# Will this change to a Trainium2 kernel pass its check?

The kernel runs 3 model parts in a row (wavlm, owsm, tinymoe) on the 8 cores of one Trainium2 chip. It is written with Tile and Bass and kept as a source tree under src/, which a build step joins into one file. The check builds it, runs it in the instruction-level simulator with the race detector on, and compares the outputs with a reference. The source before the change passes.

## The change

~~~diff
--- a/src/owsm/attend.py
+++ b/src/owsm/attend.py
@@ -41,7 +41,7 @@
                     probT=lambda n=n: t.fresh(f"probT{n % 3}")[:],
                     mix=lambda probT, h=h, i=i: mix(probT, h, i),
                     divide=True,
-                    on_act=n % 2 == 1,
+                    on_act=n % 3 > 0,
                 )
             )
     return out
--- a/src/schedule.py
+++ b/src/schedule.py
@@ -96,7 +96,11 @@
     f1.give_tokens()
     prepared = o_prep.prepare(cx, o)
     step(prepared, 8)
-    finish(f1.ups(0), zero)
+    finish(f1.ups(0))
+    for n in (2, 3, 3):
+        step(zero)
+        warm(cx, 6, n)
+    finish(zero)
     use(cx, "gelu")
     f1.activate(0)
     f0 = w_ffn.make_ffn(cx, w, 0, ((1, 2), (6, 7)), (2, 3))
--- a/src/tinymoe/qkv.py
+++ b/src/tinymoe/qkv.py
@@ -20,9 +20,11 @@
     nc.vector.tensor_tensor(t.t0[:], parts, t.cos[:], ALU.mult)
     for s in range(2):
         nc.vector.tensor_tensor(t.t1[:, :, s, :], parts[:, :, 1 - s, :], t.sin[:, :, s, :], ALU.mult)
-    for copy in range(2):
-        out = t.rot[:, :, copy, :].rearrange("b j (s e) -> b j s e", s=2)
-        nc.vector.tensor_tensor(out, t.t0[:], t.t1[:], ALU.add)
+    out = t.rot[:].rearrange("b j c (s e) -> b j c s e", s=2)
+    for s in range(2):
+        twice = [SEQ, 4, 2, HALF]
+        lo, hi = (x[:, :, s, :].unsqueeze(2).to_broadcast(twice) for x in (t.t0[:], t.t1[:]))
+        nc.vector.tensor_tensor(out[:, :, :, s, :], lo, hi, ALU.add)
     nc.scalar.copy(t.vnew[:], ps[:, 4 * HD :])
     spread_heads(cx, t)
 def spread_heads(cx, t):
~~~

## Review

The diff changes three places: the engine choice on_act in src/owsm/attend.py, the finish and warm order in src/schedule.py, and the rotary add in src/tinymoe/qkv.py. This read opens src/schedule.py around its hunk: what work stands before and after the changed lines?

~~~text
$ cat -n src/schedule.py | sed -n '56,125p'
56	def wavlm(cx, w, o, t):
57	    warm(cx, 7, 15)
58	    w_load.clear(cx, w)
59	    w_load.load_inputs(cx, w)
60	    w_load.load_vectors(cx, w)
61	    use(cx, "exp")
62	    w_load.spread_bias(cx, w)
63	    w_load.load_own(cx, w)
64	    w_load.load_weights(cx, w)
65	    o_load.load_first(cx, o)
66	    o_load.load_qkv(cx, o)
67	    w_load.load_rows(cx, w)
68	    o_load.load_vectors(cx, o)
69	    t_load.load_vectors(cx, t)
70	    o_prep.clear(cx, o)
71	    w_load.turn_tokens(cx, w)
72	    w.pack.turn(7)
73	    w_qkv.two_heads(cx, w)
74	    w_qkv.third_head(cx, w)
75	    attention = w_attend.attend(cx, w)
76	    step(attention)
77	    w_qkv.values(cx, w)
78	    finish(attention)
79	    w_attend.send_mix(cx, w)
80	    w_load.turn_own(cx, w)
81	    warm(cx, 7, 10)
82	    cx.stream.after(w_attend.take_mix(cx, w))
83	    w_load.load_down(cx, w, 0, 2)
84	    one, zero = w_out.out_proj(cx, w, 1, 3, 4, 6), w_out.out_proj(cx, w, 0, 1, 2)
85	    step(one, 3)
86	    warm(cx, 6, 1)
87	    step(one)
88	    step(zero)
89	    step(one)
90	    step(zero)
91	    for bank, pack in zip((5, 6, 7), (o.vec, o.tapvec, t.vec)):
92	        pack.turn(bank)
93	    warm(cx, 2, 2)
94	    finish(one)
95	    f1 = w_ffn.make_ffn(cx, w, 1, ((0, 5), (6, 7)), (4, 3))
96	    f1.give_tokens()
97	    prepared = o_prep.prepare(cx, o)
98	    step(prepared, 8)
99	    finish(f1.ups(0), zero)
100	    use(cx, "gelu")
101	    f1.activate(0)
102	    f0 = w_ffn.make_ffn(cx, w, 0, ((1, 2), (6, 7)), (2, 3))
103	    f0.give_tokens()
104	    ups = f1.ups(1)
105	    step(ups)
106	    cx.stream.after(cx.last_mm)
107	    w_load.load_down(cx, w, 2, 3)
108	    o_load.load_wo(cx, o)
109	    o_load.load_wout(cx, o, 0)
110	    finish(ups, f0.ups(0))
111	    f1.activate(1)
112	    f0.activate(0)
113	    finish(f1.downs(1))
114	    f1.give_sums()
115	    finish(prepared, t_load.tables(cx, t))
116	    o_load.spread_bias(cx, o)
117	    finish(f1.downs(0), f0.ups(1))
118	    f0.activate(1)
119	    use(cx, "exp")
120	    downs = f0.downs(1, each=18)
121	    last = w_ffn.last_norm(cx, w, 1, f1, 0)
122	    step(last)
123	    cx.stream.after(cx.last_mm)
124	    o_load.load_wout(cx, o, 1)
125	    weave(last, downs)
~~~

The lines show that warm(cx, 6, n) would now run between f1.ups(0) and f1.activate(0) (lines 99 to 101), while f1 is made with bank pairs (0, 5) and (6, 7) and zero with 1 and 2. This grep asks where warm, step, finish, weave, make_ffn and out_proj are defined, and who else calls warm.

~~~text
$ grep -rnE 'def (warm|step|finish|weave|make_ffn|out_proj|ups|activate|spread_heads|prepare)\b|warm\(|on_act|t\.rot|rot=|rot\b.*=|\.fresh\(|def fresh' src
src/tinymoe/plan.py:19:        rot=([SEQ, 4, 2, HD], BF),
src/tinymoe/attend.py:13:    warm(cx, 7, 3)
src/tinymoe/qkv.py:24:        out = t.rot[:, :, copy, :].rearrange("b j (s e) -> b j s e", s=2)
src/tinymoe/qkv.py:28:def spread_heads(cx, t):
src/tinymoe/qkv.py:31:    flat = t.rot[:].rearrange("b j s e -> b j (s e)")
src/wavlm/plan.py:46:    keep(t, "x", [t.fresh(f"x{i}_") for i in range(QT)])
src/wavlm/ffn.py:6:def make_ffn(cx, t, b, up_banks, down_banks):
src/wavlm/out_proj.py:5:def out_proj(cx, t, b, bank, norm_bank, warm_bank=None):
src/wavlm/out_proj.py:10:        warm(cx, warm_bank, 3)
src/wavlm/attend.py:38:                    prob=lambda n=n: t.fresh(f"prob{n % 3}"),
src/wavlm/attend.py:39:                    probT=lambda n=n: t.fresh(f"probT{n % 3}")[:],
src/wavlm/attend.py:41:                    on_act=n % 2 == 1,
src/schedule.py:57:    warm(cx, 7, 15)
src/schedule.py:81:    warm(cx, 7, 10)
src/schedule.py:86:    warm(cx, 6, 1)
src/schedule.py:93:    warm(cx, 2, 2)
src/schedule.py:134:    warm(cx, 3, 9)
src/schedule.py:152:    warm(cx, 0, 9)
src/schedule.py:198:    warm(cx, 7, 10)
src/common/pair_ffn.py:33:    def ups(self, side, each=24):
src/common/pair_ffn.py:42:    def activate(self, side):
src/common/pair_ffn.py:63:    def finish(self):
src/common/norm.py:17:        return self.plan.fresh(self.name + part)
src/common/arena.py:55:    def fresh(self, name):
src/common/arena.py:60:        self.__dict__[name] = self.fresh(name)
src/common/weave.py:3:def step(stage, chunks=1):
src/common/weave.py:6:def finish(*stages):
src/common/weave.py:10:def weave(main, *fillers):
src/common/weave.py:19:def warm(cx, bank, n):
src/common/attention.py:16:    on_act: bool = False
src/common/attention.py:42:    (cx.nc.scalar.copy if s.on_act else cx.nc.vector.tensor_copy)(s.t, src)
src/owsm/mlp.py:8:def make_ffn(cx, t, up_banks, down_banks):
src/owsm/prepare.py:11:def prepare(cx, t):
src/owsm/attend.py:40:                    prob=lambda n=n: t.fresh(f"prob{n % 3}"),
src/owsm/attend.py:41:                    probT=lambda n=n: t.fresh(f"probT{n % 3}")[:],
src/owsm/attend.py:44:                    on_act=n % 2 == 1,
~~~

The grep showed finish, step and warm in src/common/weave.py (lines 3 to 19) and the on_act reader at src/common/attention.py line 42. This read follows line 42: which pipeline stages does an attention step have, and what does the copy choice alter?

~~~text
$ cat -n src/common/attention.py | sed -n '1,75p'
1	from dataclasses import dataclass, field
2	from typing import Any, Callable
3	from src.common.hw import ACT, ALU, AX, BF, P
4	from src.common.mm import mm, transpose_tiles
5	AHEAD = 3
6	@dataclass
7	class Strip:
8	    q: Any
9	    k: Any
10	    bias: Any
11	    negmax: Any
12	    total: Any
13	    prob: Callable
14	    probT: Callable
15	    mix: Callable
16	    on_act: bool = False
17	    divide: bool = False
18	    ps: Any = field(default=None)
19	    p: Any = field(default=None)
20	    t: Any = field(default=None)
21	def score(cx, s, bank):
22	    s.ps = cx.arena.bank(bank, "score")[:, 0 : s.k.shape[1]]
23	    mm(cx, s.ps, s.q, s.k, start=True)
24	    mm(cx, s.ps, cx.consts.flip[:], s.bias, stop=True)
25	def maxima(cx, s):
26	    cx.nc.vector.tensor_reduce(s.negmax, s.ps, AX.X, ALU.max, negate=True)
27	def exponentials(cx, s):
28	    s.p = s.prob()
29	    cx.nc.scalar.activation(s.p[:], s.ps, ACT.Exp, bias=s.negmax, scale=1.0, accum_out=s.total)
30	def divide(cx, s):
31	    if s.divide:
32	        cx.nc.vector.reciprocal(s.total, s.total)
33	        cx.nc.vector.tensor_scalar(s.p[:], s.p[:], s.total, None, ALU.mult)
34	def turn(cx, s, bank):
35	    tiles = s.k.shape[1] // P
36	    s.ps = cx.arena.bank(bank, "probT_ps", BF)
37	    transpose_tiles(cx, [s.ps[:, c * P : (c + 1) * P] for c in range(tiles)], [s.p[:, c * P : (c + 1) * P] for c in range(tiles)])
38	def take(cx, s):
39	    tiles = s.k.shape[1] // P
40	    s.t = s.probT()
41	    src = s.ps[:, 0 : tiles * P].rearrange("p (c q) -> p c q", c=tiles)
42	    (cx.nc.scalar.copy if s.on_act else cx.nc.vector.tensor_copy)(s.t, src)
43	def soften(cx, strips, score_banks, turn_banks):
44	    n = len(strips)
45	    banks = len(score_banks)
46	    for i in range(min(AHEAD, n)):
47	        score(cx, strips[i], score_banks[i % banks])
48	    maxima(cx, strips[0])
49	    if n > 1:
50	        maxima(cx, strips[1])
51	    exponentials(cx, strips[0])
52	    for i in range(n + 2):
53	        if i < n:
54	            divide(cx, strips[i])
55	        if i + 2 < n:
56	            maxima(cx, strips[i + 2])
57	        if i + 1 < n:
58	            exponentials(cx, strips[i + 1])
59	        yield
60	        if i < n:
61	            turn(cx, strips[i], turn_banks[i % len(turn_banks)])
62	        if 1 <= i <= n:
63	            take(cx, strips[i - 1])
64	        if i + AHEAD < n:
65	            score(cx, strips[i + AHEAD], score_banks[(i + AHEAD) % banks])
66	        if i >= 2:
67	            strips[i - 2].mix(strips[i - 2].t)
~~~

The grep also pointed to src/tinymoe/qkv.py line 28, where spread_heads takes t.rot, the tile that the changed add writes. This read asks which instructions read rot, and whether the split of the last axis is the same in the old and the new form.

~~~text
$ cat -n src/tinymoe/qkv.py | sed -n '1,60p'
1	from concourse import bass
2	from src.common.hw import ALU, BF, P
3	from src.common.mm import mm, over, transpose_tiles
4	from src.common.norm import column_sums, inverse_root
5	from src.tinymoe.config import D, GROUP, HALF, HD, PAIRS, PAST, QW, REPEAT, ROWS, SEEN, SEQ, W
6	def norm_input(cx, t, x):
7	    nc = cx.nc
8	    nc.vector.tensor_tensor(t.sq[:], x, x, ALU.mult)
9	    ps = cx.arena.bank(0, "t_squares")[:, 0:SEQ]
10	    column_sums(cx, ps, [t.sq[:, k, :] for k in REPEAT])
11	    inverse_root(cx, t.r[:], ps, D, cx.consts.eps[:, 1:2])
12	    nc.vector.tensor_tensor(t.h[:], x, over(t.r[:], SEEN), ALU.mult)
13	    cx.exchange.from_root("t_x", *(x[:].rearrange("p k n -> p (k n)") for x in (t.hroot, t.h)))
14	def project_new(cx, t):
15	    nc = cx.nc
16	    ps = cx.arena.bank(1, "t_qkv")[0:SEQ, 0:W]
17	    for k in range(SEEN):
18	        mm(cx, ps, t.hroot[:, k, :], t.w[:, k, :], start=k == 0, stop=k == SEEN - 1)
19	    parts = ps[:, 0 : 4 * HD].rearrange("b (j s e) -> b j s e", j=4, s=2)
20	    nc.vector.tensor_tensor(t.t0[:], parts, t.cos[:], ALU.mult)
21	    for s in range(2):
22	        nc.vector.tensor_tensor(t.t1[:, :, s, :], parts[:, :, 1 - s, :], t.sin[:, :, s, :], ALU.mult)
23	    for copy in range(2):
24	        out = t.rot[:, :, copy, :].rearrange("b j (s e) -> b j s e", s=2)
25	        nc.vector.tensor_tensor(out, t.t0[:], t.t1[:], ALU.add)
26	    nc.scalar.copy(t.vnew[:], ps[:, 4 * HD :])
27	    spread_heads(cx, t)
28	def spread_heads(cx, t):
29	    nc = cx.nc
30	    ps = cx.arena.bank(2, "t_rotT", BF)
31	    flat = t.rot[:].rearrange("b j s e -> b j (s e)")
32	    transpose_tiles(cx, [ps[:, j * SEQ : (j + 1) * SEQ] for j in range(4)], [flat[:, j, :] for j in range(4)])
33	    heads = ps[:, 0 : 4 * SEQ].rearrange("p (j n s) -> p n j s", j=4, s=2)
34	    for half in range(2):
35	        rows = slice(64 * half, 64 * half + 64)
36	        src = heads[rows, :, 0:GROUP, half]
37	        dst = t.qz[rows, :, :]
38	        dst = bass.AP(dst.tensor, dst.offset + GROUP * half, [list(dst.ap[0]), [ROWS + 2 * GROUP, PAIRS], [1, GROUP]])
39	        nc.vector.tensor_copy(dst, src)
40	        nc.vector.tensor_copy(t.keysT[rows, :, PAST : PAST + 1], heads[rows, :, GROUP : GROUP + 1, half])
~~~

Those lines show soften is a generator whose take runs one turn later, the engine being the only thing on_act alters, and rot is read by spread_heads at line 31. The hazards are warm in bank 6 over f1.ups, the out_proj order, the ACT order and the broadcast access patterns. This read of src/common/weave.py asks what step, finish and warm really do.

~~~text
$ cat -n src/common/weave.py | sed -n '1,45p'
1	from src.common.hw import P
2	from src.common.mm import mm
3	def step(stage, chunks=1):
4	    for _ in range(chunks):
5	        next(stage, None)
6	def finish(*stages):
7	    for stage in stages:
8	        for _ in stage:
9	            pass
10	def weave(main, *fillers):
11	    queue = list(fillers)
12	    for _ in main:
13	        while queue:
14	            try:
15	                next(queue[0])
16	                break
17	            except StopIteration:
18	                queue.pop(0)
19	def warm(cx, bank, n):
20	    ps = cx.arena.bank(bank, "warm")
21	    z = cx.consts.zeros
22	    for _ in range(n):
23	        mm(cx, ps[:], z[:, 0:P], z[:], start=True, stop=True)
~~~

The grep for definitions also pointed to src/wavlm/out_proj.py line 5, where zero comes from and where an own warm stands at line 10. This read asks how many chunks zero has left at line 99, and which banks it takes.

~~~text
$ cat -n src/wavlm/out_proj.py | sed -n '1,50p'
1	from src.common.mm import add_tiles, bias_rows, mm
2	from src.common.norm import layer_norm
3	from src.common.weave import warm
4	from src.wavlm.config import D, KT, OWN, PART
5	def out_proj(cx, t, b, bank, norm_bank, warm_bank=None):
6	    ps = cx.arena.bank(bank, "w_y")[:, 0 : KT * OWN].rearrange("p (m n) -> p m n", m=KT)
7	    bias_rows(cx, ps, t.bo_rows, 0, KT, OWN)
8	    add_tiles(cx, ps, t.ownT[:, :, b * OWN : (b + 1) * OWN])
9	    if warm_bank is not None:
10	        warm(cx, warm_bank, 3)
11	    for j in range(4):
12	        at = OWN * b + PART * j
13	        for m in range(KT):
14	            mm(cx, ps[:, m], t.wo2[:, j, m * 128 : (m + 1) * 128], t.mixT2[:, :, at : at + PART])
15	        if j % 2:
16	            yield
17	    for j in range(2):
18	        for m in range(KT):
19	            mm(cx, ps[:, m], t.wo1[:, j, m * 128 : (m + 1) * 128], t.mixT1[:, :, b, j], stop=j == 1)
20	    yield
21	    pre, x = getattr(t, f"pre{b}"), getattr(t, f"x{b}")
22	    cx.nc.scalar.copy(pre[:], ps)
23	    yield from layer_norm(cx, getattr(t, f"norm{b}"), pre[:], range(KT), D, x[:], norm_bank, t.pack.all("g_a"), t.pack.all("b_a"))
~~~

The grep for definitions pointed to src/common/pair_ffn.py lines 33 and 42 for ups and activate. This read asks which PSUM banks f1.ups(0) fills, whether they are still held when f1.activate(0) reads them, and whether bank 6 lies among them while the new warm calls write there.

~~~text
$ cat -n src/common/pair_ffn.py | sed -n '1,75p'
1	from dataclasses import dataclass, field
2	from typing import Any, Callable
3	from src.common.hw import ALU
4	from src.common.mm import add_tiles, bias_rows, project
5	@dataclass
6	class PairFfn:
7	    cx: Any
8	    name: str
9	    x: Any
10	    residual: Any
11	    peer: Any
12	    hid: Any
13	    part: Any
14	    back: Any
15	    up: list
16	    down: list
17	    up_rows: Any
18	    down_rows: Any
19	    act: Any
20	    up_banks: tuple
21	    down_banks: tuple
22	    copy: Callable
23	    open: dict = field(default_factory=dict)
24	    parked: Any = None
25	    @property
26	    def n(self):
27	        return self.x.shape[2]
28	    def groups(self):
29	        per, ht = 512 // self.n, len(self.down)
30	        return [(first, min(per, ht - first)) for first in range(0, ht, per)]
31	    def give_tokens(self):
32	        self.cx.exchange.swap(self.name + "_x", self.peer[:], self.x)
33	    def ups(self, side, each=24):
34	        x = self.peer[:] if side else self.x
35	        for g, (first, count) in enumerate(self.groups()):
36	            bank = self.cx.arena.bank(self.up_banks[side][g], self.name + "_up")
37	            ps = bank[:, 0 : count * self.n].rearrange("p (m n) -> p m n", m=count)
38	            bias_rows(self.cx, ps, self.up_rows[:], first, count, self.n)
39	            at = slice(first * 128, (first + count) * 128)
40	            yield from project(self.cx, ps, [w[:, at] for w in self.up], [x[:, k, :] for k in range(len(self.up))], count, each=each)
41	            self.open[side, g] = ps
42	    def activate(self, side):
43	        for g, (first, count) in enumerate(self.groups()):
44	            self.cx.nc.scalar.activation(self.hid[:, first : first + count, side, :], self.open.pop((side, g)), self.act)
45	    def downs(self, side, each=24):
46	        kt = self.x.shape[1]
47	        bank = self.cx.arena.bank(self.down_banks[side], self.name + "_down")
48	        ps = bank[:, 0 : kt * self.n].rearrange("p (m n) -> p m n", m=kt)
49	        if side == 0:
50	            bias_rows(self.cx, ps, self.down_rows[:], 0, kt, self.n)
51	            add_tiles(self.cx, ps, self.residual)
52	        hid = [self.hid[:, k, side, :] for k in range(len(self.down))]
53	        yield from project(self.cx, ps, self.down, hid, kt, first=side == 1, last=side == 1, each=each)
54	        self.open[side] = ps
55	    def give_sums(self):
56	        self.copy(self.part[:], self.open.pop(1))
57	        self.cx.exchange.swap(self.name + "_y", self.back[:], self.part[:])
58	    def park(self, tile):
59	        self.cx.nc.scalar.copy(tile[:], self.open.pop(0))
60	        self.parked = tile
61	    def finish_parked(self, out):
62	        self.cx.nc.vector.tensor_tensor(out, self.parked[:], self.back[:], ALU.add)
63	    def finish(self):
64	        ps = self.open.pop(0)
65	        add_tiles(self.cx, ps, self.back[:], stop=True)
66	        return ps
~~~

The grep pointed to src/common/arena.py line 55 for fresh, and attention.py line 22 takes its PSUM through cx.arena.bank. This read asks how banks and fresh tiles are placed.

~~~text
$ cat -n src/common/arena.py | sed -n '1,75p'
1	from contextlib import ExitStack
2	from dataclasses import dataclass
3	from concourse import bass
4	from src.common.hw import BANK, F32, P, size_of
5	KB = 1024
6	SIZES = {
7	    "const": 10.5,
8	    "swap": 24,
9	    "attn": 54,
10	    "ffn": 36.5,
11	    "work": 21.5,
12	    "mid": 46,
13	    "own": 15,
14	}
15	REGIONS, _at = {}, 0
16	for _name, _kb in SIZES.items():
17	    REGIONS[_name] = (int(_at * KB), int(_kb * KB))
18	    _at += _kb
19	class Book:
20	    def __init__(self, region, start=0):
21	        self.base, self.size = REGIONS[region]
22	        self.at, self.region = start, region
23	    def take(self, shape, dtype):
24	        n = size_of(dtype)
25	        for d in shape[1:]:
26	            n *= d
27	        n = -(-n // 32) * 32
28	        here = self.at
29	        self.at += n
30	        assert self.at <= self.size, f"region {self.region}: {self.at} of {self.size} bytes"
31	        return self.base + here
32	@dataclass
33	class Slot:
34	    offset: int
35	    shape: tuple
36	    dtype: object
37	class Arena:
38	    def __init__(self, tc):
39	        self.tc, self.stack = tc, ExitStack()
40	        self.sbuf = self.stack.enter_context(tc.tile_pool(name="arena", bufs=1))
41	        self.psum = self.stack.enter_context(tc.tile_pool(name="banks", bufs=1, space=bass.MemoryType.PSUM))
42	    def tile(self, slot, name):
43	        return self.sbuf.tile(list(slot.shape), slot.dtype, name=name, offset=slot.offset)
44	    def bank(self, i, name, dtype=F32, banks=1):
45	        cols = banks * BANK // size_of(dtype)
46	        return self.psum.tile([P, cols], dtype, name=name, offset=i * BANK)
47	    def close(self):
48	        self.stack.close()
49	class Plan:
50	    def __init__(self, arena, prefix):
51	        self.__dict__.update(arena=arena, prefix=prefix, slots={})
52	    def put(self, book, **tiles):
53	        for name, (shape, dtype) in tiles.items():
54	            self.slots[name] = Slot(book.take(shape, dtype), shape, dtype)
55	    def fresh(self, name):
56	        return self.arena.tile(self.slots[name], self.prefix + name)
57	    def __getattr__(self, name):
58	        if name not in self.slots:
59	            raise AttributeError(name)
60	        self.__dict__[name] = self.fresh(name)
61	        return self.__dict__[name]
~~~

Those lines show f1.ups(0) fills banks 0 and 5 and zero bank 1 with norm bank 2, so warm in bank 6 misses both. Still open: who holds bank 6 then (o.tapvec was turned there, line 91), and the broadcast form. This grep asks which code takes banks and uses unsqueeze or to_broadcast.

~~~text
$ grep -rnE 'to_broadcast|unsqueeze|arena\.bank\(|tapvec|def turn|last_mm' src
src/tinymoe/finish.py:5:    ps = cx.arena.bank(0, "t_out")[:, 0 : KT * SEQ].rearrange("p (m n) -> p m n", m=KT)
src/tinymoe/finish.py:14:    ps = cx.arena.bank(1, "t_sum")[:, 0 : KT * SEQ].rearrange("p (m n) -> p m n", m=KT)
src/tinymoe/finish.py:21:        rows = cx.arena.bank(2 + h, "t_y2_ps", BF)
src/tinymoe/attend.py:7:    both = cx.arena.bank(3, "t_score", banks=2)
src/tinymoe/attend.py:22:    ps = cx.arena.bank(5, "t_probT_ps", BF)
src/tinymoe/attend.py:29:    mix = cx.arena.bank(6, "t_mix")[0:HD, 0:ROWS]
src/tinymoe/load.py:8:        loads.append((t.turn[:, i, :], cx.ins["tinymoe_" + key][:, :].to_broadcast([SEQ, HALF])))
src/tinymoe/load.py:47:def turn_keys(cx, t, banks):
src/tinymoe/load.py:49:        ps = cx.arena.bank(banks[p % 2], "t_keysT_ps", BF)
src/tinymoe/qkv.py:9:    ps = cx.arena.bank(0, "t_squares")[:, 0:SEQ]
src/tinymoe/qkv.py:16:    ps = cx.arena.bank(1, "t_qkv")[0:SEQ, 0:W]
src/tinymoe/qkv.py:30:    ps = cx.arena.bank(2, "t_rotT", BF)
src/wavlm/finish.py:4:def turn_back(cx, t, b, bank):
src/wavlm/finish.py:5:    ps = cx.arena.bank(bank, "w_y0_ps", BF)
src/wavlm/out_proj.py:6:    ps = cx.arena.bank(bank, "w_y")[:, 0 : KT * OWN].rearrange("p (m n) -> p m n", m=KT)
src/wavlm/attend.py:13:            self.bank = cx.arena.bank(5 + i // 2, "w_mix")
src/wavlm/attend.py:51:    ps = cx.arena.bank(0, "w_mixT_ps", BF)
src/wavlm/load.py:60:def turn_tokens(cx, t):
src/wavlm/load.py:62:        ps = cx.arena.bank(i, "w_xT_ps", BF)
src/wavlm/load.py:66:def turn_own(cx, t):
src/wavlm/load.py:67:    ps = cx.arena.bank(7, "w_ownT_ps", BF)
src/wavlm/qkv.py:11:    ps = cx.arena.bank(bank, name)
src/wavlm/qkv.py:31:        ps = cx.arena.bank(6 + i % 2, "w_v")
src/schedule.py:91:    for bank, pack in zip((5, 6, 7), (o.vec, o.tapvec, t.vec)):
src/schedule.py:106:    cx.stream.after(cx.last_mm)
src/schedule.py:123:    cx.stream.after(cx.last_mm)
src/schedule.py:138:    cx.stream.after(cx.last_mm)
src/schedule.py:164:    cx.stream.after(cx.last_mm)
src/schedule.py:174:    cx.stream.after(cx.last_mm)
src/schedule.py:184:    cx.stream.after(cx.last_mm)
src/schedule.py:200:    w_finish.store(cx, w, 1, cx.last_mm)
src/schedule.py:202:    w_finish.store(cx, w, 0, cx.last_mm)
src/common/mm.py:3:    cx.last_mm = cx.nc.tensor.matmul(out, lhsT, rhs, start=start, stop=stop, skip_group_check=True)
src/common/mm.py:6:    return ap.unsqueeze(2).to_broadcast([p, m, n])
src/common/mm.py:9:    return ap.unsqueeze(1).to_broadcast([p, m, n])
src/common/pair_ffn.py:36:            bank = self.cx.arena.bank(self.up_banks[side][g], self.name + "_up")
src/common/pair_ffn.py:47:        bank = self.cx.arena.bank(self.down_banks[side], self.name + "_down")
src/common/norm.py:22:    ps = cx.arena.bank(bank, "ln_sums")
src/common/norm.py:27:    ps = cx.arena.bank(bank, "ln_vars")
src/common/pack.py:21:    def turn(self, bank):
(72 lines in all)
~~~

The broadcast form is in use at src/common/mm.py lines 6 and 9; the bank grep was cut at 40 of 72 lines, so holders of bank 6 stay open. Line 21 of src/common/pack.py is the turn that line 91 runs in bank 6. This read asks how long that bank is read after turn.

~~~text
$ cat -n src/common/pack.py | sed -n '1,45p'
1	from src.common.arena import Plan
2	from src.common.hw import BF, F32, P
3	class Pack:
4	    def __init__(self, cx, book, name, rows):
5	        assert rows <= P
6	        self.cx, self.rows, self.at, self.where, self.name = cx, rows, 0, {}, name
7	        self.tiles = Plan(cx.arena, name)
8	        self.tiles.put(book, rows=([P, P], BF), cols=([P, rows], F32))
9	        self.loads = []
10	        cx.nc.gpsimd.memset(self.tiles.rows[:], 0.0)
11	    def add(self, key, vector):
12	        n, raw, at = vector.shape[0], self.tiles.rows, self.at
13	        full, rest = divmod(n, P)
14	        if full:
15	            self.loads.append((raw[at : at + full, :], vector[: full * P].rearrange("(r c) -> r c", c=P)))
16	        if rest:
17	            self.loads.append((raw[at + full : at + full + 1, :rest], vector[full * P :].rearrange("(r c) -> r c", r=1)))
18	        self.at += full + (rest > 0)
19	        assert self.at <= self.rows, self.name
20	        self.where[key] = (at, self.at - at)
21	    def turn(self, bank):
22	        nc = self.cx.nc
23	        ps = self.cx.arena.bank(bank, self.name + "_ps", BF)
24	        nc.tensor.transpose(ps[:, :P], self.tiles.rows[:], self.cx.consts.ident[:])
25	        nc.vector.tensor_copy(self.tiles.cols[:, : self.at], ps[:, : self.at])
26	    def col(self, key, i=0):
27	        at, n = self.where[key]
28	        assert i < n
29	        return self.tiles.cols[:, at + i : at + i + 1]
30	    def all(self, key):
31	        at, n = self.where[key]
32	        return self.tiles.cols[:, at : at + n]
~~~

The grep for definitions showed prepare at src/owsm/prepare.py line 11, and src/schedule.py lines 97, 98 and 115 leave prepared paused after eight chunks while the new warm calls run. This read asks which PSUM banks prepare takes and whether any, bank 6 above all, is still to be read at that pause.

~~~text
$ cat -n src/owsm/prepare.py | sed -n '1,60p'
1	from src.common.conv import diagonals
2	from src.common.hw import ACT, ALU
3	from src.common.mm import mm, spread
4	from src.owsm.config import HALF, KT, MERGE_TAPS, TAPS, WIDE
5	def clear(cx, t):
6	    m = cx.nc.gpsimd.memset
7	    for tile in (t.norm, t.parts, t.gate):
8	        m(tile[:], 0.0)
9	    m(t.q0[64:128, :], 0.0)
10	    m(t.q1[0:64, :], 0.0)
11	def prepare(cx, t):
12	    nc = cx.nc
13	    for i, key in enumerate(("b_a", "b_g")):
14	        nc.vector.tensor_copy(t.ba[:, i * KT : (i + 1) * KT], t.vec.all(key))
15	    yield
16	    sel = cx.consts.ident[0:HALF, 0:HALF].unsqueeze(2).unsqueeze(3).to_broadcast([HALF, HALF, 2, WIDE])
17	    nc.vector.tensor_tensor(t.edge[:], t.mask[:].unsqueeze(1).to_broadcast([HALF, HALF, 2, WIDE]), sel, ALU.mult)
18	    for f in range(2):
19	        yield from diagonals(cx, t.diag[:, f], [t.tapvec.col("taps", 2 * j + f) for j in range(TAPS)])
20	    for branch in range(2):
21	        mid = t.tapvec.all(f"merge1{branch}")
22	        nc.vector.tensor_scalar(mid, mid, 1.0, None, ALU.add)
23	        for f in range(HALF):
24	            yield from diagonals(cx, t.mdiag[:, branch * HALF + f], [t.tapvec.col(f"merge{j}{branch}", f) for j in range(MERGE_TAPS)])
25	def fold(cx, t, w, tiles, norm, own, bank):
26	    nc = cx.nc
27	    ps = cx.arena.bank(bank, "o_bias_ps")
28	    first = KT * (norm == "g")
29	    for n, i in enumerate(tiles):
30	        for k in range(KT):
31	            mm(cx, ps[:, n : n + 1], w[:, k, n * 128 : (n + 1) * 128], t.ba[:, first + k : first + k + 1], start=n + k == 0, stop=k == KT - 1)
32	    for n, i in enumerate(tiles):
33	        nc.vector.tensor_tensor(t.bias[:, i : i + 1], ps[:, n : n + 1], own[n], ALU.add)
34	    yield
35	    gains = t.vec.all("g_" + norm)
36	    for k in range(KT):
37	        if k % 2:
38	            nc.scalar.activation(w[:, k, :], w[:, k, :], ACT.Copy, scale=gains[:, k : k + 1])
39	        else:
40	            nc.vector.tensor_scalar(w[:, k, :], w[:, k, :], gains[:, k : k + 1], None, ALU.mult)
41	    yield
42	    nc.vector.tensor_tensor(w[:, 0:2, :], w[:, 0:2, :], w[:, 6:8, :], ALU.add)
43	    yield
44	def fold_inputs(cx, t, bank):
45	    return fold(cx, t, t.win, range(4), "g", [t.vec.col(f"b_in{i // 2}", i % 2) for i in range(4)], bank)
46	def fold_qkv(cx, t, bank):
47	    return fold(cx, t, t.wqkv, range(4, 7), "a", [t.vec.col("b_" + s) for s in "qkv"], bank)
~~~

The bank grep showed src/common/norm.py lines 22 and 27 taking the norm bank twice, and out_proj.py line 23 runs this norm as the chunks of zero. This read asks where its yields fall, since the warm matmuls now stand between those chunks.

~~~text
$ cat -n src/common/norm.py | sed -n '1,55p'
1	from src.common.hw import ACT, ALU, BF, F32, P
2	from src.common.mm import mm, over
3	def column_sums(cx, out, tiles):
4	    for i, t in enumerate(tiles):
5	        mm(cx, out, cx.consts.ones[:], t, start=i == 0, stop=i == len(tiles) - 1)
6	def centre(cx, out, z, sums, count):
7	    m = z.shape[1]
8	    cx.nc.vector.scalar_tensor_tensor(out, over(sums, m), -1.0 / count, z, ALU.mult, ALU.add)
9	def inverse_root(cx, out, sums, count, eps):
10	    cx.nc.scalar.activation(out, sums, ACT.Ln, bias=eps, scale=1.0 / count)
11	    cx.nc.scalar.activation(out, out, ACT.Exp, scale=-0.5)
12	class NormTiles:
13	    def __init__(self, plan, book, name, m, n):
14	        plan.put(book, **{name + "_c": ([P, m, n], BF), name + "_sq": ([P, m, n], BF), name + "_r": ([P, n], F32)})
15	        self.plan, self.name = plan, name
16	    def get(self, part):
17	        return self.plan.fresh(self.name + part)
18	def layer_norm(cx, tiles, z, order, count, out, bank, gain=None, bias=None):
19	    nc = cx.nc
20	    m, n = z.shape[1], z.shape[2]
21	    c, sq, r = tiles.get("_c"), tiles.get("_sq"), tiles.get("_r")
22	    ps = cx.arena.bank(bank, "ln_sums")
23	    column_sums(cx, ps[:, 0:n], [z[:, t, :] for t in order])
24	    yield
25	    centre(cx, c[:], z, ps[:, 0:n], count)
26	    nc.vector.tensor_tensor(sq[:], c[:], c[:], ALU.mult)
27	    ps = cx.arena.bank(bank, "ln_vars")
28	    column_sums(cx, ps[:, 0:n], [sq[:, t, :] for t in order])
29	    yield
30	    inverse_root(cx, r[:], ps[:, 0:n], count, cx.consts.eps[:, 0:1])
31	    nc.vector.tensor_tensor(out if gain is None else c[:], c[:], over(r[:], m), ALU.mult)
32	    if gain is not None:
33	        for t in range(m):
34	            g, b = gain[:, t : t + 1], bias[:, t : t + 1]
35	            if t % 3 == 2:
36	                nc.scalar.activation(out[:, t, :], c[:, t, :], ACT.Identity, bias=b, scale=g)
37	            else:
38	                nc.vector.tensor_scalar(out[:, t, :], c[:, t, :], g, b, ALU.mult, ALU.add)
39	    yield
~~~

src/common/pack.py lines 23 to 25 show the bank of turn is read once, by a vector copy issued inside turn; lines 11 to 24 of prepare take no bank directly; norm.py yields after sums, after vars and at the end. Open: the lib code that orders overlapping banks, src/owsm/attend.py around its hunk, and diagonals. Does the changed kernel pass the check?

## Verdict

1. The change splits the remaining chunks of zero with warm matmuls in bank 6, sends two of three probT copies to the scalar engine, and writes both halves of rot with broadcast inputs.
2. Bank 6: f1.ups(0) holds banks 0 and 5 (schedule.py 95, pair_ffn.py 36); zero holds 1 and 2 (line 84). The earlier o.tapvec tile there has its copy out issued within turn (pack.py 23-25). Later f1.ups(1) takes bank 6 anew. The wait between those tiles likely comes from Tile; that code was not read.
3. zero: two chunks ran at lines 88 and 90. The three steps end after wo1, ln_sums and ln_vars (out_proj.py 20, norm.py 24, 29); finish(zero) runs Ln and Exp before use of gelu, as before.
4. on_act chooses only the engine at attention.py 42. take(i-1) still follows turn(i-1) and precedes mix(i-1), so program order gives no cycle; other work on the scalar queue was not read, and weighs as open.
5. rot: for each j, copy, s and e the sum is t0 plus t1 at the same j, s, e, as in the old loop. spread_heads reads it afterwards (qkv.py 27, 31). A four-axis broadcast into vector.tensor_tensor stands in owsm/prepare.py 16-17.
6. The largest risk is bank 6, where, in the lines read, no reader of the earlier o.tapvec tile comes after the warm writes. It likely passes.

Forecast: passes.

## The check

~~~text
tile_stack_wavlm_owsm_tinymoe.py: 42 modules, 1792 lines
Relative error of output 0 in the simulator: 5.339e-03
Relative error of output 1 in the simulator: 7.684e-03
Relative error of output 2 in the simulator: 8.363e-03
1 passed
~~~

## What the pass rests on

The check printed 1 passed, so the bank choice of the new warm calls held. Their bank 6 misses banks 0 and 5, which wait for f1.activate(0). What stays open is the lib code behind it. This grep asks where lib/concourse/tile.py handles the release of a tile and the placing of an overlapping one.

~~~text
$ grep -rnE 'release|overlap|offset' lib/concourse/tile.py
(library or docs, not printed)
~~~

Those lines of lib/concourse/tile.py, near 2724 to 2736, speak of pools being released, and point to a Rust part for pool allocations; they do not show the release of a single tile with an offset. This grep asks where docs/ describes a tile slot, its release and an explicit offset.

~~~text
$ grep -rnE 'tile slot|slot.*releas|releas.*(tile|slot)|offset=|waiting for tile|stale|potentially conflicting' docs
(library or docs, not printed)
~~~

The release of one tile lies in a Rust part, which leaves the library stubs. This grep asks which lines of lib/concourse name a tile slot, an offset given to a tile, or the messages for a tile that is read after its place was taken.

~~~text
$ grep -rnE 'tile slot|slot.*releas|releas.*slot|last access|explicit offset|offset: .*int.*None|potentially conflicting|fixed offset' lib/concourse
(library or docs, not printed)
~~~

The docs grep pointed to docs/trainium-docs/programming-models/02-tile.md, line 48 on tiles with offsets and line 246 on a release that depends on all accessors; the lib grep gave no rule. This read asks what a first write into an overlapping place waits for.

~~~text
$ cat -n docs/trainium-docs/programming-models/02-tile.md | sed -n '44,70p'
(library or docs, not printed)
~~~

For tiles placed with offset=, the page lets the first write go ahead only after the last use of the tiles that were written earlier on the same bytes; a warm in bank 5 would thus wait for f1.activate(0), line 101, unless the scheduler moves it. docs/SKILL.md line 167 names a manual schedule. This grep asks whether src/ opens Tile with a fixed order.

~~~text
$ grep -rnE 'manual_schedule|TileContext|schedule=|priority|def use|\buse\(' src
src/schedule.py:38:    with tc.manual_schedule(engines=ORDERED):
src/schedule.py:61:    use(cx, "exp")
src/schedule.py:104:    use(cx, "gelu")
src/schedule.py:123:    use(cx, "exp")
src/schedule.py:139:    use(cx, "gelu")
src/schedule.py:147:    use(cx, "exp")
src/schedule.py:181:    use(cx, "silu")
src/schedule.py:196:    use(cx, "exp")
src/common/tables.py:6:def use(cx, name):
~~~

src/schedule.py line 38 opens a manual schedule for the engines in ORDERED, whose members were not printed, so PE and scalar order is likely kept as written. Banks 0 and 5 stay taken by f1.ups(0) until f1.activate(0). This patch moves the new warm calls from bank 6 to bank 5: does the build or the run then fail, and with what message?

Safety rests on bank 6 for the warm matmuls between the chunks of zero: its earlier o.tapvec tile is copied out in pack.py line 25. In bank 5 the first warm write waits for the last use of the second f1_up tile, f1.activate(0) on the scalar engine. That activation stands behind the Ln and Exp of zero (norm.py 10 and 11), which need sums that the tensor engine issues after the warm. With both engines likely in written order, a cycle closes and Tile should refuse it.

~~~diff
--- a/src/schedule.py
+++ b/src/schedule.py
@@ -99,7 +99,7 @@
     finish(f1.ups(0))
     for n in (2, 3, 3):
         step(zero)
-        warm(cx, 6, n)
+        warm(cx, 5, n)
     finish(zero)
     use(cx, "gelu")
     f1.activate(0)
~~~

Deadlock at the build: Tile's scheduler likely reports the warm tile in bank 5 waiting for a slot held by the f1 up tile, before the 8 cores run.

~~~text
tile_stack_wavlm_owsm_tinymoe.py: 42 modules, 1792 lines
E   concourse.bass_interp.DeadlockException: Deadlock detected!
E   Tile warm_1229 (needed by I-1230, InstMatmult from src/common/mm.py:3) is waiting for a slot of tag 'offset=10240 bytes=2048 bufs=1 align_bytes=32' of pool 'banks' (bufs=1); all of that tag's slots are held by w_ffn1_up_1191.
E   If the tiles on a line above must be live at the same time, raise bufs= for their tag or give some of them another tag.
E   If tiles on the same bytes must be live at the same time, give one of them other bytes, for example with offset= or a larger ring window.
Core 0 deadlocked waiting for tile slot warm_1229 (space=PSUM, bytes=262144, tag=Some("offset=10240 bytes=2048 bufs=1 align_bytes=32_banks_100")) in I-1230
(cores stuck: [0]; every core's waits and its program are in check.log)
1 failed
~~~

## Why

In src/schedule.py the new warm matmuls stand between f1.ups(0), which fills banks 0 and 5, and f1.activate(0), which reads them. zero uses bank 1 with norm bank 2; the warm tiles take bank 6, whose earlier o.tapvec tile is copied out inside Pack.turn. This version passed. With the warm tiles in bank 5, Tile's scheduler refused the build: a warm matmul waited for a slot held by w_ffn1_up. As written, f1.activate(0) follows zero's Ln and Exp on the scalar engine, and the sums these need are issued after the first warm matmul. The runs do not isolate that engine order, the on_act split or the rot broadcast. Between f1.ups(0) and f1.activate(0), norm tiles in bank 2 held, warm tiles added in bank 6 held too, and warm tiles in bank 5 failed.

Read before the verdict: src/schedule.py:56-125, src/common/attention.py:1-75, src/tinymoe/qkv.py:1-60, src/common/weave.py:1-45, src/wavlm/out_proj.py:1-50, src/common/pair_ffn.py:1-75, src/common/arena.py:1-75, src/common/pack.py:1-45, src/owsm/prepare.py:1-60, src/common/norm.py:1-55.
